# Will this change to a Trainium2 kernel pass its check?

The kernel runs 3 model parts in a row (sana, mpt1b, qwenmoe) on the 8 cores of one Trainium2 chip. It is written with Tile and Bass and kept as a source tree under src/, which a build step joins into one file. The check builds it, runs it in the instruction-level simulator with the race detector on, and compares the outputs with a reference. The source before the change passes.

## The change

~~~diff
--- a/src/common/arena.py
+++ b/src/common/arena.py
@@ -27,7 +27,7 @@
         for other, a, b, f, l in self.placed:
             assert hi <= a or b <= lo or last < f or l < first, f"{name} and {other} share bytes"
         self.placed.append((name, lo, hi, first, last))
-        self.made.append((self.nc.alloc_sbuf_tensor_at(name, list(shape), dtype, offset=self.base + lo), last))
+        self.made.append((self.nc.alloc_sbuf_tensor_at(name, list(shape), dtype, offset=self.base + lo), first, last))
         return self.made[-1][0]
 class Shelf:
     def __init__(self, arena, region, offset=0):
--- a/src/common/banks.py
+++ b/src/common/banks.py
@@ -4,6 +4,7 @@
     def __init__(self, nc, es, i):
         self.t = es.enter_context(nc.psum_tensor(f"bank{i}", [128, 512], F32))
         self.free = ()
+        self.used = False
     @property
     def f32(self):
         return self.t[:]
@@ -17,5 +18,6 @@
         bank = self.banks[self.i % len(self.banks)]
         self.i += 1
         wait(pe, *bank.free)
+        bank.used = True
         return bank
 
--- a/src/common/consts.py
+++ b/src/common/consts.py
@@ -7,7 +7,7 @@
     def __init__(self, e, shelf):
         nc, pool, dve = e.nc, e.pool, e.dve
         self.identf = shelf.put("identf", [P, P], F32, 0, 6)
-        self.ident = shelf.put("ident", [P, P], BF, 0, 6)
+        self.ident = shelf.put("ident", [P, P], BF, 0, 7)
         self.ones = shelf.put("ones", [P, P], BF, 0, 6)
         self.blocks = shelf.put("blocks", [P, P], F32, 0, 1)
         self.eps = shelf.put("eps", [P, 2], F32, 0, 6)
--- a/src/common/env.py
+++ b/src/common/env.py
@@ -15,6 +15,9 @@
         self.wide = Ring(banks[4:8])
         self.stream = Stream(tc)
         self.exchange = Exchange(tc)
-    def tensors(self, phase):
-        return [t[:] for t, last in self.arena.made if last >= phase] + [b.t[:] for b in self.banks]
+    def begin(self):
+        for bank in self.banks:
+            bank.used = False
+    def tensors(self, first, last):
+        return [t[:] for t, a, b in self.arena.made if a <= last and b >= first] + [b.t[:] for b in self.banks if b.used]
 
--- a/src/mpt1b/order.py
+++ b/src/mpt1b/order.py
@@ -4,7 +4,6 @@
     e, c, m = k.e, k.c, k.m
     Gm = prepare.make_G(e, m, k.more, "mpt1b_g_m", [m.G_read])
     down = lambda *pieces: [prepare.load_down(e, m, k.ins, i, [*k.free_sana, e.pe.at()]) for i in pieces]
-    keys = lambda *pieces: [qprep.load_keys(e, k.q, k.ins, i, [e.pe.at()]) for i in pieces]
     down(0, 1)
     QK, T, S, X, here, M, C, x2 = {}, {}, {}, {}, {}, {}, {}, {}
     def scored(t):
@@ -16,11 +15,11 @@
     for t in range(3):
         M[t] = columns.merged(e, c, m, t, x[t])
         QK[t] = qkv.queries_keys(e, c, m, t, x[t], k.gw_qkv, M[t], [lambda: scored(t - 1)] if t else [])
-        down(2 * t + 2) if t < 2 else keys(0)
+        down(2 * t + 2)
         qkv.values(e, m, t, M[t], [lambda: mixed(t - 1)] if t else [])
-        down(2 * t + 3) if t < 2 else keys(1)
+        down(2 * t + 3) if t < 2 else None
     scored(2)
-    down(6, 7)
+    down(7)
     gw = prepare.fold(e, m, "up", [Gm])
     def residual(t, *calls):
         y = attend.residual(e, m, t, k.p.y0[:, t + 1, 0:256], here[t], calls)
@@ -29,21 +28,22 @@
     residual(0)
     mixed(2)
     residual(1, lambda: send(0))
-    keys(2)
     residual(2, lambda: send(1))
-    keys(3)
     send(2)
     return x2, gw
 def first_tile(k, x2, gw):
     e, c, m, q = k.e, k.c, k.m, k.q
-    qprep.load_query(e, q, k.ins, [e.pe.at()])
+    for i in range(4):
+        qprep.load_keys(e, q, k.ins, i, [e.pe.at()])
+    qprep.load_query(e, q, k.ins, [])
     k.M = [columns.merged(e, c, m, 3, x2[0])]
-    k.H = {0: mlp.hidden(e, c, m, 0, x2[0], gw, k.M[0])}
+    H = mlp.hidden(e, c, m, 0, x2[0], gw, k.M[0])
     k.y0.send(k.p.y0_all, k.p.y0[:], [k.y0_made, x2[2]])
     qprep.load_weights(e, q, k.ins, [e.pe.at()])
     e.nc.scalar.preload_act_table_set(k.ROOTS)
     k.M += [columns.merged(e, c, m, 3 + t, x2[t]) for t in (1, 2)]
-    k.part = mlp.parts(e, m, 0, mlp.turned(e, c, m, 0, k.H[0]))
+    k.part = mlp.parts(e, m, 0, mlp.turned(e, c, m, 0, H))
+    k.H = [mlp.hidden(e, c, m, 1, x2[1], gw, k.M[1])]
     k.y0.finish()
 def last(k, t, here):
     y = mlp.summed(k.e, k.c, k.m, t, here)
--- a/src/mpt1b/plan.py
+++ b/src/mpt1b/plan.py
@@ -6,40 +6,39 @@
         a, self.mine = e.arena, mine
         self.w_qkv = a.place("mw_qkv", "M", 0, [P, KT, 3 * COLS], BF, 0, 3)
         self.w_o = a.place("mw_o", "M", 24576, [P, KT, COLS], BF, 0, 3)
-        self.w_up = a.place("mw_up", "D", 0, [P, KT, HIDDEN], BF, 1, 5)
+        self.w_up = a.place("mw_up", "D", 20736, [P, KT, HIDDEN], BF, 1, 5)
         self.w_down = a.place("mw_down", "E", 0, [P, HT, D], BF, 3, 6)
         self.xT = [a.place(f"mxT{t}", "XT", 4608 * (5 + t), [P, KT, P], BF, 3, 3) for t in range(TILES)]
-        self.x2T = [a.place(f"mx2T{t}", "XT", 4608 * (5 + t), [P, KT, P], BF, 4, 5 if t else 4) for t in range(TILES)]
+        self.x2T = [a.place(f"mx2T{t}", "XT", 4608 * (5 + t), [P, KT, P], BF, 4, 4 + t // 2) for t in range(TILES)]
         self.mixT = [a.place(f"mmixT{t}", "XT", 4608 * (1 + t), [P, KT, P], BF, 3, 3) for t in range(TILES)]
-        self.got = [a.place(f"mgot{t}", "XT", 4608 * (1 + t), [P, 8, COLS], BF, 4, 6 if t else 5) for t in range(TILES)]
-        self.y1_all = [a.place(f"y1_all{t}", "XT", 4608 * i, [P, 8, COLS], BF, 6 if t else 5, 6) for t, i in enumerate((5, 1, 7))]
+        self.got = [a.place(f"mgot{t}", "XT", 4608 * (1 + t), [P, 8, COLS], BF, 4, 5 + t) for t in range(TILES)]
+        self.y1_all = [a.place(f"y1_all{t}", "XT", 4608 * i, [P, 8, COLS], BF, 5 + t, 6 + t // 2) for t, i in enumerate((5, 1, 7))]
         self.part = [a.place(f"mpart{i}", "XT", 4608 * 4 * i, [P, D], BF, 4, 6) for i in range(2)]
-        s = Shelf(a, "D", 40960)
+        s, end = Shelf(a, "D", 8192), Shelf(a, "D", 53504)
         self.qkN = [s.put(f"mqkN{i}", [P, 2 * COLS], BF, 3, 3) for i in range(2)]
         self.vN = s.put("mvN", [P, TILES, COLS], BF, 3, 3)
         self.qkT = s.put("mqkT", [P, 4, T], BF, 3, 3)
         self.s = [s.put(f"ms{h}", [P, T], F32, 3, 3) for h in range(2)]
         self.p = [s.put(f"mp{h}", [P, T], BF, 3, 3) for h in range(2)]
-        self.pT = [s.put(f"mpT{h}", [P, T], BF, 3, 3) for h in range(2)]
-        self.bias = s.put("mbias", [P, 2, T], F32, 1, 3)
-        s = Shelf(a, "D", 40960)
+        self.bias = end.put("mbias", [P, 2, T], F32, 1, 3)
+        self.pT = [x.put(f"mpT{h}", [P, T], BF, 3, 3) for h, x in enumerate((s, end))]
+        self.gap, self.hide = (a.place(f"m{n}", "D", 8192 + at, [P, w], F32, 1, 1) for n, at, w in (("gap", 0, T), ("hide", 1536, P)))
+        s = Shelf(a, "D", 8192)
         self.hid = [s.put(f"mhid{i}", [P, HIDDEN], BF, 4, 6) for i in range(2)]
         self.hidT = [s.put(f"mhidT{i}", [P, HT, P], BF, 4, 6) for i in range(2)]
-        self.gap = a.place("mgap", "D", 40960, [P, T], F32, 1, 1)
-        self.hide = a.place("mhide", "D", 40960 + 1536, [P, P], F32, 1, 1)
         s = small
-        self.x2 = s.put("mx2", [P, TILES, COLS], F32, 3, 6)
-        self.y1 = s.put("my1", [P, TILES, COLS], BF, 5, 6)
+        self.x2 = s.put("mx2", [P, TILES, COLS], F32, 3, 7)
+        self.y1 = s.put("my1", [P, TILES, COLS], BF, 5, 7)
         self.xc = [s.put(f"mxc{i}", [P, COLS], BF, 2, 3) for i in range(2)]
         self.own = s.put("mown", [P, 2, COLS], BF, 0, 3)
         self.slope_bf = s.put("mslope_bf", [P, 2], BF, 0, 2)
         self.slope = s.put("mslope", [P, 4], F32, 0, 2)
         self.stat = [s.put(f"mstat{i}", [P, 8], F32, 2, 3) for i in range(2 * TILES)]
         self.stats = [s.put(f"mstats{i}", [P, 8, 8], F32, 2, 4) for i in range(2 * TILES)]
-        self.tmp = [s.put(f"mtmp{i}", [P, 8], F32, 2, 5 if i > TILES else 4) for i in range(2 * TILES)]
+        self.tmp = [s.put(f"mtmp{i}", [P, 8], F32, 2, 4 + i // 5) for i in range(2 * TILES)]
         self.red = [s.put(f"mred{h}", [P, 8], F32, 3, 3) for h in range(2)]
-        self.md = [s.put(f"mmd{i}", [P, P], BF, 0, 5 if i else 4) for i in range(TILES)]
-        self.rows = [s.put(f"mrows{i}", [P, P], BF, 2, 5 if i > TILES else 4) for i in range(2 * TILES)]
+        self.md = [s.put(f"mmd{i}", [P, P], BF, 0, 4 + i // 2) for i in range(TILES)]
+        self.rows = [s.put(f"mrows{i}", [P, P], BF, 2, 4 + i // 5) for i in range(2 * TILES)]
         self.G = s.put("mG", [P, 17, 32], BF, 0, 3)
         s = Shelf(a, "W", 24576)
         self.gw_qkv = s.put("mgw_qkv", [P, 3 * COLS], BF, 3, 3)
--- a/src/mpt1b/prepare.py
+++ b/src/mpt1b/prepare.py
@@ -12,9 +12,9 @@
     for i, n in enumerate("qkv"):
         e.stream.put(f"m_{n}", [rows_of(m.w_qkv[:, :, COLS * i:COLS * i + COLS], I[f"mpt1b_w_{n}"])])
     e.stream.put("m_o", [rows_of(m.w_o[:], I["mpt1b_w_o"])])
-def load_up(e, m, I, k, after):
-    m.up_loads.append(f"m_up{k}")
-    e.stream.put(m.up_loads[-1], [(m.w_up[:, i, :], I["mpt1b_w_up"][P * i:P * i + P, :]) for i in (2 * k, 2 * k + 1)], after)
+def load_up(e, m, I, first, last, after):
+    m.up_loads.append(f"m_up{first}")
+    e.stream.put(m.up_loads[-1], [(m.w_up[:, i, :], I["mpt1b_w_up"][P * i:P * i + P, :]) for i in range(first, last)], after)
 def load_down(e, m, I, k, after):
     m.down_loads.append(f"m_down{k}")
     e.stream.put(m.down_loads[-1], [(m.w_down[:, k, :], I["mpt1b_w_down"][P * k:P * k + P, :])], after)
--- a/src/qwenmoe/plan.py
+++ b/src/qwenmoe/plan.py
@@ -8,18 +8,19 @@
         self.w_q = a.place("qw_q", "W", 16384, [P, KT, COLS], BF, 4, 6)
         self.w_kv = a.place("qw_kv", "M", 0, [P, KT, 2, COLS], BF, 4, 6)
         self.vals = a.place("qvals", "M", 16384, [P, PAIRS, 2, P], BF, 5, 6)
-        self.w_o = a.place("qw_o", "D", 32768, [P, KT, COLS], BF, 1, 6)
+        self.w_o = a.place("qw_o", "D", 0, [P, KT, COLS], BF, 1, 6)
         s = Shelf(a, "W", 28160)
         self.b3 = s.put("qb3", [B, 3 * COLS], BF, 3, 6)
         self.cs = s.put("qcs", [B, 2, 64], BF, 3, 6)
-        s = Shelf(a, "D", 49152)
+        s = Shelf(a, "D", 16384)
         self.qkv = s.put("qqkv", [B, 3 * COLS], F32, 4, 6)
-        self.rot = s.put("qrot", [B, 4, 2, 64], F32, 4, 6)
-        self.sin = s.put("qsin", [B, 4, 2, 64], F32, 4, 6)
         self.mine = s.put("qmine", [P, 2, B], BF, 4, 6)
         self.xT = s.put("qxT", [P, KT, B], BF, 4, 6)
         self.mixT = s.put("qmixT", [P, KT, B], BF, 4, 6)
-        s = Shelf(a, "D")
+        s = Shelf(a, "D", 53504)
+        self.rot = s.put("qrot", [B, 4, 2, 64], F32, 4, 6)
+        self.sin = s.put("qsin", [B, 4, 2, 64], F32, 4, 6)
+        s = Shelf(a, "D", 20736)
         self.xg = s.put("qxg", [P, KT, B], BF, 6, 6)
         self.sq = s.put("qsq", [P, KT, B], BF, 6, 6)
         self.sc = s.put("qsc", [B, 2, S + 1], F32, 6, 6)
--- a/src/sana/loads.py
+++ b/src/sana/loads.py
@@ -12,20 +12,18 @@
 def matrix(dst, w, cols):
     rest = w[2048:2240, cols].rearrange("(p j) n -> j p n", j=2)
     return [(dst[:, 0:16, :], w[0:2048, cols].rearrange("(k p) n -> p k n", p=P)), *((dst[0:96, 16 + j, :], rest[j]) for j in range(2))]
-def split(dst, w, cuts):
-    return [x for cols, at, n in cuts.parts for x in matrix(dst[:, :, at:at + n], w, cols)]
-def mix_order(dst, w, cuts):
-    main, rest = [], []
-    for cols, at, n in cuts.parts:
-        d, v = dst[:, :, at:at + n], w[:, cols]
-        f = v[0:7 * HEADS, :].rearrange("(r f) n -> r f n", f=HEADS)
-        pairs = d[:, 0:14, :].rearrange("p (r j) n -> p r j n", j=2)
-        main += [(pairs[:, :, j, :], f[:, P * j:P * j + P, :].rearrange("r p n -> p r n")) for j in range(2)]
-        main += [(d[64:112, 14, :], v[2016:2064, :]), (d[112:128, 14, :], v[2064:2080, :]), (d[:, 15, :], v[2080:2208, :])]
-        for r in range(8):
-            first = HEADS * r + 256 if r < 7 else 2208
-            rest.append((d[16 * r:16 * r + 16, 16:18, :], v[first:first + 32, :].rearrange("(j p) n -> p j n", p=16)))
-    return main, rest
+def part(dst, w, cuts, i):
+    cols, at, n = cuts.parts[i]
+    return matrix(dst[:, :, at:at + n], w, cols)
+def mix_order(dst, w, cuts, i):
+    cols, at, n = cuts.parts[i]
+    d, v = dst[:, :, at:at + n], w[:, cols]
+    f = v[0:7 * HEADS, :].rearrange("(r f) n -> r f n", f=HEADS)
+    pairs = d[:, 0:14, :].rearrange("p (r j) n -> p r j n", j=2)
+    main = [(pairs[:, :, j, :], f[:, P * j:P * j + P, :].rearrange("r p n -> p r n")) for j in range(2)]
+    main += [(d[64:112, 14, :], v[2016:2064, :]), (d[112:128, 14, :], v[2064:2080, :]), (d[:, 15, :], v[2080:2208, :])]
+    first = [HEADS * r + 256 for r in range(7)] + [2208]
+    return main, [(d[16 * r:16 * r + 16, 16:18, :], v[x:x + 32, :].rearrange("(j p) n -> p j n", p=16)) for r, x in enumerate(first)]
 def row(dst, v, cuts):
     return [(dst[:, at:at + n], v[cols].unsqueeze(0).to_broadcast((dst.shape[0], n))) for cols, at, n in cuts.parts]
 def columns(dst, x, cuts):
--- a/src/sana/mlp.py
+++ b/src/sana/mlp.py
@@ -40,7 +40,7 @@
     return e.exchange.send(f"x2{t}", [stats, *spread(p, slot, p.xt[4 + t])], slot, [m, (e.dve, centred)])
 def fold_up(e, p, ready):
     nc = e.nc
-    e.stream.wait(nc.tensor, "s_mup")
+    e.stream.wait(nc.tensor, "s_mup", "s_mup_rest")
     wait(nc.tensor, *ready)
     bank = e.side.take(nc.tensor)
     out = bank.f32[:, 0:COLS]
@@ -73,7 +73,7 @@
     return e.exchange.send(f"hid{t}", spread(p, slot, p.xt[t]), slot, [m])
 def output(e, c, p, t, arrived, meanwhile=()):
     nc, v, src = e.nc, e.nc.vector, p.xt[t]
-    e.stream.wait(nc.tensor, "s_mdown")
+    e.stream.wait(nc.tensor, "s_mdown", "s_mdown_rest")
     wait(nc.tensor, arrived, p.one[t])
     bank = e.acc.take(nc.tensor)
     out = bank.f32[:, 0:COLS]
--- a/src/sana/order.py
+++ b/src/sana/order.py
@@ -15,7 +15,9 @@
     k.more.turn(e, c)
     G = prepare.make_G(e, p, k.more)
     ready(2), head("k", 2), head("v", 0), head("v", 1, lambda: ready(3))
+    mprep.load_up(e, m, k.ins, 0, 8, [(e.dve, N[3])])
     head("v", 2), head("k", 3), head("v", 3)
+    mprep.load_up(e, m, k.ins, 8, 16, [A["k", 3]])
     here = {}
     divided = lambda t: N.__setitem__(t, state.divided(e, p, t, [A["q", t], ksum]))
     turned = lambda t: qT.__setitem__(t, state.queries(e, c, p, t, N[t]))
@@ -37,19 +39,16 @@
     return here, lambda: mixed(3)
 def tail(k, here, mixed):
     e, c, p, m = k.e, k.c, k.p, k.m
-    up = lambda i: mprep.load_up(e, m, k.ins, i, [e.pe.at()])
     e.stream.wait(e.nc.vector, "s_xo", "m_own")
     C, x2, M, H, hid, x = {}, {}, {}, {}, {}, {}
     send = lambda t: x2.__setitem__(t, mlp.send_residual(e, c, p, t, C[t]))
     for t in range(4):
         C[t] = mlp.residual(e, c, p, t, here[t], [lambda: send(t - 1)] if t else [mixed])
-        up(t)
     k.alibi = mprep.alibi(e, m, k.phase0)
     M = {t: mlp.merged(e, c, p, t, x2[t]) for t in range(2)}
     sent = lambda t: hid.__setitem__(t, mlp.send_hidden(e, c, p, t, H[t]))
     for t in range(4):
         H[t] = mlp.hidden(e, c, p, t, x2[t], k.gw, M[t], [lambda: sent(t - 1)] if t else [lambda: send(3)])
-        up(4 + t)
         if t == 1:
             e.nc.scalar.preload_act_table_set(k.ROOTS)
             M |= {t: mlp.merged(e, c, p, t, x2[t]) for t in (2, 3)}
--- a/src/sana/plan.py
+++ b/src/sana/plan.py
@@ -4,9 +4,9 @@
 class Plan:
     def __init__(self, e, small):
         a = e.arena
-        self.w = {m: a.place(f"sw_{m}", "D", 10368 * i, [P, KT, HEADS], BF, 0, 0) for i, m in enumerate("kvq")}
-        self.x = a.place("sx", "D", 31104, [P, TILES, D], BF, 0, 0)
-        self.xn = [a.place(f"sxn{i}", "D", 49024 + 4480 * i, [P, D], BF, 0, 0) for i in range(2)]
+        self.w = {m: a.place(f"sw_{m}", "D", at, [P, KT, HEADS], BF, 0, 0) for m, at in (("q", 0), ("v", 10368), ("k", 47616))}
+        self.x = a.place("sx", "D", 20736, [P, TILES, D], BF, 0, 0)
+        self.xn = [a.place(f"sxn{i}", "D", 38656 + 4480 * i, [P, D], BF, 0, 0) for i in range(2)]
         self.w |= {m: a.place(f"sw_{m}", "W", 10080 * i, [P, KT, COLS], BF, 0, 2) for i, m in enumerate(("o", "mup", "mdown"))}
         self.xt = [a.place(f"xt{i}", "XT", 4608 * i, [P, KT, P], BF, 0, 2) for i in range(8)]
         s = Shelf(a, "E")
--- a/src/sana/prepare.py
+++ b/src/sana/prepare.py
@@ -1,6 +1,6 @@
 from src.common.consts import ALU
 from src.common.ticks import wait
-from src.sana.loads import Slices, columns, matrix, mix_order, row, split
+from src.sana.loads import Slices, columns, matrix, mix_order, part, row
 def first_loads(e, p, I, gains):
     nc, put = e.nc, e.stream.put
     cuts = e.cuts = Slices(nc, nc.sync)
@@ -11,18 +11,19 @@
     tile(0), gains.load(e, p.gain_rows, p.gain_ends, "sp"), tile(1), mat("k"), tile(2), mat("v"), tile(3), mat("q")
 def late_loads(e, p, I):
     zero = e.dve.mark(e.nc.vector.memset(p.w["o"][0:64, 14, :], 0.0))
-    main, _ = mix_order(p.w["o"], I["sana_w_o"], e.cuts)
-    e.stream.put("s_o", main, [(e.dve, zero)])
+    p.zero = e.dve, zero
+    e.stream.put("s_o", mix_order(p.w["o"], I["sana_w_o"], e.cuts, 0)[0], [p.zero])
     for m in ("mup", "mdown"):
-        bias = [(p.w[m][96:97, 16, at:at + n], I[f"sana_b_{m}"][cols].unsqueeze(0)) for cols, at, n in e.cuts.parts] if m == "mdown" else []
-        e.stream.put(f"s_{m}", split(p.w[m], I[f"sana_w_{m}"], e.cuts) + bias)
-def small_loads(e, p, I):
-    here = Slices(e.nc, e.nc.gpsimd)
-    put = lambda name, pairs: e.stream.put(name, pairs, queue="pool")
+        e.stream.put(f"s_{m}", part(p.w[m], I[f"sana_w_{m}"], e.cuts, 0))
+def small_loads(e, p, I, here):
+    put = lambda name, pairs, after=(): e.stream.put(name, pairs, after, queue="pool")
     put("s_b_out", [x for i, m in enumerate(("o", "mup")) for x in row(p.b_out[:, i, :], I[f"sana_b_{m}"], here)])
     put("s_xo", columns(p.xo, I["sana_x"], here) + row(p.gm[:], I["sana_g_m"], here))
-    put("s_o_rest", mix_order(p.w["o"], I["sana_w_o"], here)[1])
-    return here
+    (_, wide), (main, narrow) = (mix_order(p.w["o"], I["sana_w_o"], here, i) for i in range(2))
+    put("s_o_rest", main + wide + narrow, [p.zero])
+    put("s_mup_rest", part(p.w["mup"], I["sana_w_mup"], here, 1))
+    bias = [(p.w["mdown"][96:97, 16, at:at + n], I["sana_b_mdown"][cols].unsqueeze(0)) for cols, at, n in here.parts]
+    put("s_mdown_rest", part(p.w["mdown"], I["sana_w_mdown"], here, 1) + bias)
 def make_G(e, p, gains):
     g, pool = e.nc.gpsimd, e.pool
     g.memset(p.own[:], 1.0)
--- a/src/schedule.py
+++ b/src/schedule.py
@@ -9,6 +9,7 @@
 from src.qwenmoe import attend as qattend, order as qwenmoe, prepare as qprep, tokens
 from src.qwenmoe.plan import Plan as QwenPlan
 from src.sana import order as sana, prepare
+from src.sana.loads import Slices
 from src.sana.plan import Plan as SanaPlan
 FIRST = ("sana_g_a", "sana_b_a")
 MORE = ("sana_g_m", "sana_b_m", "mpt1b_g_a", "mpt1b_g_m", "qwenmoe_g_a")
@@ -29,7 +30,9 @@
         prepare.first_loads(e, p, ins, self.gains)
         self.more.load(e, p.more_rows, p.more_ends, "pool")
         prepare.late_loads(e, p, ins)
-        mprep.small_loads(e, self.m, ins, prepare.small_loads(e, p, ins))
+        here = Slices(e.nc, e.nc.gpsimd)
+        mprep.small_loads(e, self.m, ins, here)
+        prepare.small_loads(e, p, ins, here)
         mprep.load_attention(e, self.m, ins)
         prepare.clear(e, p)
         mprep.start(e, self.m)
@@ -39,24 +42,23 @@
     def second(self):
         e, c, m, q = self.e, self.c, self.m, self.q
         qprep.load_values(e, q, self.ins, [])
-        H = [mmlp.hidden(e, c, m, 1, self.x2[1], self.gw, self.M[1])]
         self.keys = [qprep.turn_keys(e, c, q, i) for i in range(8)][6:]
         x = tokens.handed_over(e, c, q, m.y1, mpt1b.last(self, 0, self.part))
-        H.append(mmlp.hidden(e, c, m, 2, self.x2[2], self.gw, self.M[2]))
+        self.H.append(mmlp.hidden(e, c, m, 2, self.x2[2], self.gw, self.M[2]))
         self.read = [e.pe.at()]
         e.nc.scalar.preload_act_table_set(self.ROOTS)
-        s = qwenmoe.Steps(self, x)
+        s, h = qwenmoe.Steps(self, x), mmlp.turned(e, c, m, 1, self.H[0])
         s.project()
-        h = mmlp.turned(e, c, m, 1, H[0])
-        here = [mmlp.parts(e, m, 1, h, [[], [s.query], [s.score], [s.soften]])]
-        h = mmlp.turned(e, c, m, 2, H[1])
-        here.append(mmlp.parts(e, m, 2, h, [[], [s.weigh], [s.mix], []]))
-        mpt1b.last(self, 1, here[0])
-        y = qattend.output(e, c, q, s.here)
-        self.y2.send(q.y2_all[:], q.y2[:], [y])
-        mpt1b.last(self, 2, here[1])
+        here = mmlp.parts(e, m, 1, h, [[], [s.query], [s.score], [s.soften]])
+        h = mmlp.turned(e, c, m, 2, self.H[1])
+        self.part = mmlp.parts(e, m, 2, h, [[], [s.weigh], [s.mix], []])
+        mpt1b.last(self, 1, here)
+        self.y2.send(q.y2_all[:], q.y2[:], [qattend.output(e, c, q, s.here)])
         self.y1.finish()
         self.y2.finish()
+    def third(self):
+        mpt1b.last(self, 2, self.part)
+        self.y1.finish()
         self.e.exchange.finish()
     def end(self, sem):
         nc = self.e.nc
@@ -76,11 +78,18 @@
                 part = k.p.y0_all[:, r - 1] if r else k.p.y0[:]
                 nc.sync.dma_start(out=y0[:, :, 256 * r:256 * r + 256], in_=part[:, :, 0:256])
                 nc.sync.dma_start(out=y0[:, :, 2048 + 24 * r:2072 + 24 * r], in_=part[:, :, 256:280])
-        done, end = {}, tc.alloc_semaphore("end")
+        y1 = lambda t: nc.sync.dma_start(out=outs[1][128 * t:128 * t + 128, :].rearrange("p (r n) -> p r n", r=8), in_=k.m.y1_all[t][:])
+        done, end = {}, tc.alloc_semaphore("end2")
         with tc.tile_critical(name="second", done=done):
+            k.e.begin()
             k.second()
-            done[end, k.end(end)] = k.e.tensors(5)
-        for t in range(3):
-            nc.sync.dma_start(out=outs[1][128 * t:128 * t + 128, :].rearrange("p (r n) -> p r n", r=8), in_=k.m.y1_all[t][:])
+            done[end, k.end(end)] = k.e.tensors(5, 6)
+        y1(0), y1(1)
         nc.sync.dma_start(out=outs[2][:, :].rearrange("p (r n) -> p r n", r=8), in_=k.q.y2_all[:])
+        done, end = {}, tc.alloc_semaphore("end3")
+        with tc.tile_critical(name="third", done=done):
+            k.e.begin()
+            k.third()
+            done[end, k.end(end)] = k.e.tensors(7, 7)
+        y1(2)
 
~~~

## Review

The change moves tiles in region D, splits the second critical section and reroutes loads. How does src/schedule.py order the first and second critical sections?

~~~text
$ cat -n src/schedule.py | sed -n '1,80p'
1	from contextlib import ExitStack
2	from src.common.arena import Shelf
3	from src.common.consts import Consts
4	from src.common.env import Env
5	from src.common.gains import Gains
6	from src.common.outputs import Home, Spread
7	from src.mpt1b import mlp as mmlp, order as mpt1b, prepare as mprep
8	from src.mpt1b.plan import Plan as MptPlan
9	from src.qwenmoe import attend as qattend, order as qwenmoe, prepare as qprep, tokens
10	from src.qwenmoe.plan import Plan as QwenPlan
11	from src.sana import order as sana, prepare
12	from src.sana.plan import Plan as SanaPlan
13	FIRST = ("sana_g_a", "sana_b_a")
14	MORE = ("sana_g_m", "sana_b_m", "mpt1b_g_a", "mpt1b_g_m", "qwenmoe_g_a")
15	class Stack:
16	    ROOTS = "natural_log_exp_and_others"
17	    def __init__(self, tc, es, ins):
18	        self.ins, self.e = ins, Env(tc, es)
19	        self.shelf = Shelf(self.e.arena, "S")
20	        self.y0, self.y1, self.y2 = Home(self.e, "y0"), Spread(self.e, "y1"), Spread(self.e, "y2")
21	    def start(self):
22	        e, ins = self.e, self.ins
23	        e.nc.scalar.preload_act_table_set(self.ROOTS)
24	        self.c = Consts(e, self.shelf)
25	        self.gains, self.more = (Gains(e, self.shelf, n, [(v, ins[v]) for v in vs], l) for n, vs, l in (("gains", FIRST, 0), ("more_gains", MORE, 6)))
26	        p = self.p = SanaPlan(e, self.shelf)
27	        self.m, self.q = MptPlan(e, self.shelf, p.mine), QwenPlan(e)
28	        self.q.ident16 = self.c.ident[0:16, 0:16]
29	        prepare.first_loads(e, p, ins, self.gains)
30	        self.more.load(e, p.more_rows, p.more_ends, "pool")
31	        prepare.late_loads(e, p, ins)
32	        mprep.small_loads(e, self.m, ins, prepare.small_loads(e, p, ins))
33	        mprep.load_attention(e, self.m, ins)
34	        prepare.clear(e, p)
35	        mprep.start(e, self.m)
36	    def first(self):
37	        self.x2, self.gw = mpt1b.attention(self, sana.tail(self, *sana.attention(self)))
38	        mpt1b.first_tile(self, self.x2, self.gw)
39	    def second(self):
40	        e, c, m, q = self.e, self.c, self.m, self.q
41	        qprep.load_values(e, q, self.ins, [])
42	        H = [mmlp.hidden(e, c, m, 1, self.x2[1], self.gw, self.M[1])]
43	        self.keys = [qprep.turn_keys(e, c, q, i) for i in range(8)][6:]
44	        x = tokens.handed_over(e, c, q, m.y1, mpt1b.last(self, 0, self.part))
45	        H.append(mmlp.hidden(e, c, m, 2, self.x2[2], self.gw, self.M[2]))
46	        self.read = [e.pe.at()]
47	        e.nc.scalar.preload_act_table_set(self.ROOTS)
48	        s = qwenmoe.Steps(self, x)
49	        s.project()
50	        h = mmlp.turned(e, c, m, 1, H[0])
51	        here = [mmlp.parts(e, m, 1, h, [[], [s.query], [s.score], [s.soften]])]
52	        h = mmlp.turned(e, c, m, 2, H[1])
53	        here.append(mmlp.parts(e, m, 2, h, [[], [s.weigh], [s.mix], []]))
54	        mpt1b.last(self, 1, here[0])
55	        y = qattend.output(e, c, q, s.here)
56	        self.y2.send(q.y2_all[:], q.y2[:], [y])
57	        mpt1b.last(self, 2, here[1])
58	        self.y1.finish()
59	        self.y2.finish()
60	        self.e.exchange.finish()
61	    def end(self, sem):
62	        nc = self.e.nc
63	        for engine in (nc.tensor, nc.scalar, nc.vector, nc.gpsimd, nc.sync):
64	            engine.drain().then_inc(sem, 1)
65	        return 5
66	def run(tc, ins, outs):
67	    nc = tc.nc
68	    with ExitStack() as es:
69	        k = Stack(tc, es, ins)
70	        with tc.tile_critical(name="first"):
71	            k.start()
72	            k.first()
73	        y0 = outs[0][:, :].rearrange("(t p) d -> p t d", p=128)
74	        with tc.If(nc.sync.partition_id() == 0):
75	            for r in range(8):
76	                part = k.p.y0_all[:, r - 1] if r else k.p.y0[:]
77	                nc.sync.dma_start(out=y0[:, :, 256 * r:256 * r + 256], in_=part[:, :, 0:256])
78	                nc.sync.dma_start(out=y0[:, :, 2048 + 24 * r:2072 + 24 * r], in_=part[:, :, 256:280])
79	        done, end = {}, tc.alloc_semaphore("end")
80	        with tc.tile_critical(name="second", done=done):
~~~

The change moves tiles in region D and keeps the first phase of each tile in arena.py. What does each line of arena.py hold?

~~~text
$ grep -rnE . src/common/arena.py
1:from concourse import mybir
2:REGIONS = {}
3:_top = 0
4:for _name, _bytes in (
5:    ("XT", 8 * 4608),
6:    ("D", 57984),
7:    ("W", 30240),
8:    ("M", 32768),
9:    ("E", 32768),
10:    ("S", 22112),
11:):
12:    REGIONS[_name] = (_top, _bytes)
13:    _top += _bytes
14:class Arena:
15:    def __init__(self, nc, es):
16:        self.nc, self.placed, self.made = nc, [], []
17:        self.base = -(-nc.sbuf_base // 32) * 32
18:        assert self.base + _top <= nc.sbuf_usable_end, (self.base, _top)
19:        es.enter_context(nc.sbuf_tensor("arena", [128, self.base + _top - nc.sbuf_base], mybir.dt.uint8))
20:    def place(self, name, region, offset, shape, dtype, first, last):
21:        size = mybir.dt.size(dtype)
22:        for n in shape[1:]:
23:            size *= n
24:        start, room = REGIONS[region]
25:        assert offset % 32 == 0 and offset + size <= room, (name, offset, size, room)
26:        lo, hi = start + offset, start + offset + size
27:        for other, a, b, f, l in self.placed:
28:            assert hi <= a or b <= lo or last < f or l < first, f"{name} and {other} share bytes"
29:        self.placed.append((name, lo, hi, first, last))
30:        self.made.append((self.nc.alloc_sbuf_tensor_at(name, list(shape), dtype, offset=self.base + lo), last))
31:        return self.made[-1][0]
32:class Shelf:
33:    def __init__(self, arena, region, offset=0):
34:        self.arena, self.region, self.offset = arena, region, offset
35:    def put(self, name, shape, dtype, first, last):
36:        t = self.arena.place(name, self.region, self.offset, shape, dtype, first, last)
37:        size = mybir.dt.size(dtype)
38:        for n in shape[1:]:
39:            size *= n
40:        self.offset += -(-size // 32) * 32
(41 lines in all)
~~~

Arena lines 25 to 28 check room and overlap by declared phase only, so a lifetime declared too short is not caught. Schedule.py lines 36 to 60 showed the old order, with y1 finished once at line 58; the change calls y1.finish twice. How do Home and Spread in outputs.py send and finish, and which semaphores do they wait on?

~~~text
$ grep -rnE . src/common/outputs.py
1:from concourse.replica_groups import get_cc_xor_peer_info
2:from src.common.ticks import Tick, wait
3:ENGINES, PIECES = 8, 4
4:def few(mask):
5:    bits = [i for i in range(16) if mask >> i & 1][:ENGINES]
6:    assert len(bits) == ENGINES
7:    return sum(1 << i for i in bits)
8:class Home:
9:    def __init__(self, e, name):
10:        self.e = e
11:        self.sent, self.arrive = Tick(e.tc, f"{name}_sent"), Tick(e.tc, f"{name}_here", fresh=True)
12:    def send(self, dst, src, ready):
13:        g = self.e.nc.gpsimd
14:        wait(g, *ready)
15:        for arm in g.switch_core_id(n=128):
16:            r = arm.logical % 8
17:            if r:
18:                peer = get_cc_xor_peer_info(arm.logical, r)
19:                for i in range(PIECES):
20:                    rows = slice(32 * ((i + r) % PIECES), 32 * ((i + r) % PIECES) + 32)
21:                    g.remote_dma(dst[rows, r - 1], src[rows], self.arrive.sem, self.sent.sem, peer.peer_pid, peer.peer_routing_id, few(peer.peer_dma_mask))
22:                g.sem_inc(self.arrive.sem, 7 * PIECES * ENGINES)
23:            else:
24:                g.sem_inc(self.sent.sem, PIECES * ENGINES)
25:        self.sent.n += PIECES * ENGINES
26:        self.arrive.n += 7 * PIECES * ENGINES
27:    def finish(self):
28:        wait(self.e.nc.gpsimd, self.arrive.at(), self.sent.at())
29:class Spread:
30:    def __init__(self, e, name):
31:        self.e = e
32:        self.sent, self.arrive = Tick(e.tc, f"{name}_sent"), Tick(e.tc, f"{name}_here", fresh=True)
33:    def send(self, dst, src, ready):
34:        g = self.e.nc.gpsimd
35:        wait(g, *ready)
36:        op = g.remote_dma_broadcast_einops(dst, src, remote_sem=self.arrive.sem, local_sem=self.sent.sem, repeat="R p n -> S p R n")
37:        self.arrive.n += op.ins.remote_sem_inc()
38:        self.sent.n += g.remote_dma_broadcast_local_sem_inc
39:    def finish(self):
40:        wait(self.e.nc.gpsimd, self.arrive.at(), self.sent.at())
~~~

Outputs.py lines 29 to 40 showed one arrive count shared by the three y1 sends; the change waits for two of them before a third send. Hazard named: a fast core's third send may meet a slow core's wait. The change also moves sw_q to D 0, sx to D 20736, sw_k to D 47616 and loads w_up early after N[3] and A of k,3. What runs in sana/order.py around those marks?

~~~text
$ cat -n src/sana/order.py | sed -n '1,68p'
1	from src.mpt1b import columns, prepare as mprep
2	from src.qwenmoe import prepare as qprep
3	from src.sana import inputs, mix, mlp, prepare, qkv, state
4	def attention(k):
5	    e, c, p, m = k.e, k.c, k.p, k.m
6	    T, A, qT, N = {}, {}, {}, {}
7	    head = lambda n, t, *calls: A.__setitem__((n, t), qkv.head_columns(e, c, p, n, t, T[t], calls))
8	    normed = lambda t: N.__setitem__(t, inputs.normed(e, c, p, t))
9	    def ready(t):
10	        T[t] = inputs.turned(e, c, p, k.gains, t, N[t])
11	        if t < 2:
12	            normed(t + 2)
13	    normed(0), k.gains.turn(e, c), normed(1)
14	    ready(0), ready(1), head("k", 0), head("k", 1)
15	    k.more.turn(e, c)
16	    G = prepare.make_G(e, p, k.more)
17	    ready(2), head("k", 2), head("v", 0), head("v", 1, lambda: ready(3))
18	    head("v", 2), head("k", 3), head("v", 3)
19	    here = {}
20	    divided = lambda t: N.__setitem__(t, state.divided(e, p, t, [A["q", t], ksum]))
21	    turned = lambda t: qT.__setitem__(t, state.queries(e, c, p, t, N[t]))
22	    mixed = lambda t: here.__setitem__(t, mix.mixed(e, p, t, [bd, qT[t]]))
23	    head("q", 0)
24	    bd, ksum = state.states(e, c, p, [A["k", 3], A["v", 3]])
25	    divided(0)
26	    head("q", 1, lambda: turned(0))
27	    divided(1)
28	    head("q", 2, lambda: mixed(0), lambda: turned(1))
29	    divided(2)
30	    head("q", 3, lambda: mixed(1), lambda: turned(2))
31	    divided(3)
32	    k.phase0 = [e.pe.at()]
33	    e.stream.wait(e.nc.tensor, "s_b_out")
34	    mixed(2)
35	    k.gw = mlp.fold_up(e, p, [G])
36	    turned(3)
37	    return here, lambda: mixed(3)
38	def tail(k, here, mixed):
39	    e, c, p, m = k.e, k.c, k.p, k.m
40	    up = lambda i: mprep.load_up(e, m, k.ins, i, [e.pe.at()])
41	    e.stream.wait(e.nc.vector, "s_xo", "m_own")
42	    C, x2, M, H, hid, x = {}, {}, {}, {}, {}, {}
43	    send = lambda t: x2.__setitem__(t, mlp.send_residual(e, c, p, t, C[t]))
44	    for t in range(4):
45	        C[t] = mlp.residual(e, c, p, t, here[t], [lambda: send(t - 1)] if t else [mixed])
46	        up(t)
47	    k.alibi = mprep.alibi(e, m, k.phase0)
48	    M = {t: mlp.merged(e, c, p, t, x2[t]) for t in range(2)}
49	    sent = lambda t: hid.__setitem__(t, mlp.send_hidden(e, c, p, t, H[t]))
50	    for t in range(4):
51	        H[t] = mlp.hidden(e, c, p, t, x2[t], k.gw, M[t], [lambda: sent(t - 1)] if t else [lambda: send(3)])
52	        up(4 + t)
53	        if t == 1:
54	            e.nc.scalar.preload_act_table_set(k.ROOTS)
55	            M |= {t: mlp.merged(e, c, p, t, x2[t]) for t in (2, 3)}
56	    qprep.load_out(e, k.q, k.ins, k.phase0)
57	    Ga = mprep.make_G(e, m, k.more, "mpt1b_g_a", [])
58	    gone = lambda t: x.__setitem__(t, columns.send(e, c, m, t, m.xT[t], C[t]))
59	    for t in range(4):
60	        y = mlp.output(e, c, p, t, hid[t], [lambda: gone(t - 2)] if t > 1 else [lambda: sent(3)] if t == 0 else [])
61	        if t > 0:
62	            C[t - 1] = columns.centred(e, m, t - 1, p.y0[:, t, 0:256], y)
63	    e.nc.scalar.preload_act_table_set(k.ROOTS)
64	    k.free_sana = [e.pe.at(), e.act.at(), e.dve.at(), *(s.at() for s in e.exchange.sent)]
65	    k.gw_qkv = mprep.fold(e, m, "qkv", [Ga])
66	    gone(2)
67	    k.y0_made = y
68	    return x
~~~

Hazard named: mw_up now covers D bytes 20736 to 53504, on top of sx, sxn and part of sw_k. Which lines of inputs.py read or write p.x and p.xn?

~~~text
$ grep -rnE . src/sana/inputs.py
1:from src.common.consts import ACT, ALU, P
2:from src.common.norm import roots
3:from src.common.ticks import wait
4:from src.sana.config import EPS_COL, KT, ROWS
5:def normed(e, c, p, t):
6:    nc, v, dve = e.nc, e.nc.vector, e.dve
7:    x, bn, tmp, xn = p.x[:, t, :], p.bn[t % 2], p.tmp[t], p.xn[t % 2]
8:    e.stream.wait(v, f"x{t}")
9:    for i in range(5):
10:        m = dve.mark(v.bn_stats(out=bn[:, i, :], in_=x[:, 448 * i:448 * i + 448]))
11:    wait(v, (dve, m))
12:    got = dve.mark(v.bn_aggr(out=tmp[:, 0:2], in_=bn[:].rearrange("p i s -> p (i s)")))
13:    wait(nc.scalar, (dve, got))
14:    root = roots(e, tmp[:, 1:2], c.eps[:, EPS_COL:EPS_COL + 1], tmp[:, 2:3], tmp[:, 3:4])
15:    wait(v, (e.act, root), p.xn_free[t % 2])
16:    return dve.mark(v.tensor_scalar(out=xn[:], in0=x, scalar1=tmp[:, 0:1], scalar2=tmp[:, 3:4], op0=ALU.subtract, op1=ALU.mult))
17:SHARES = ((0, 5, "act"), (5, 10, "act"), (10, KT, "dve"))
18:def turned(e, c, p, gains, t, ready):
19:    nc, pe, xn, out, marks = e.nc, e.nc.tensor, p.xn[t % 2], p.xt[4 + t], []
20:    wait(pe, (e.dve, ready))
21:    for lo, hi, who in SHARES:
22:        bank = e.wide.take(pe)
23:        for k in range(lo, hi):
24:            src = xn[:, P * k:P * k + P] if k < 16 else xn[:, 2048:2240].rearrange("p (f j) -> p f j", j=2)[:, :, k - 16]
25:            last = pe.transpose(bank.bf16[0:ROWS[k], P * (k - lo):P * (k - lo) + P], src, c.ident[:])
26:        eng, tick = (nc.scalar, e.act) if who == "act" else (nc.vector, e.dve)
27:        m = e.pe.mark(last)
28:        wait(eng, (e.pe, m), (e.dve, gains.made))
29:        for k in range(lo, hi):
30:            r = ROWS[k]
31:            o, i = out[0:r, k, :], bank.bf16[0:r, P * (k - lo):P * (k - lo) + P]
32:            g, b = gains.column("sana_g_a", k, r), gains.column("sana_b_a", k, r)
33:            if who == "act":
34:                last = nc.scalar.activation(out=o, in_=i, func=ACT.Identity, bias=b, scale=g)
35:            else:
36:                last = nc.vector.tensor_scalar(out=o, in0=i, scalar1=g, scalar2=b, op0=ALU.mult, op1=ALU.add)
37:        bank.free = ((tick, tick.mark(last)),)
38:        marks.append(bank.free[0])
39:    p.xn_free[t % 2] = (e.pe, m)
40:    return marks[1:]
~~~

The head matmuls read the three sw tiles. Which engines does sana/qkv.py use, and which mark does the head function return as A for k, q and v?

~~~text
$ grep -rnE . src/sana/qkv.py
1:from src.common.consts import ACT
2:from src.common.project import project
3:from src.common.ticks import wait
4:from src.sana.config import BIASED, HEADS
5:def head_columns(e, c, p, m, t, ready, meanwhile=()):
6:    nc, h = e.nc, p.xt[4 + t]
7:    dst = {"q": p.qN, "k": p.kN, "v": p.vN}[m][:, t, :]
8:    e.stream.wait(nc.tensor, f"s_{m}")
9:    wait(nc.tensor, *ready)
10:    bank = e.acc.take(nc.tensor)
11:    out = bank.f32[:, 0:HEADS]
12:    last = project(nc.tensor, out, lambda k: h[:, k, :], lambda k: p.w[m][:, k, :], BIASED, (), meanwhile)
13:    done = e.pe.mark(last)
14:    if m == "v":
15:        wait(nc.vector, (e.pe, done))
16:        mark = e.dve, e.dve.mark(nc.vector.tensor_copy(dst, out))
17:    else:
18:        wait(nc.scalar, (e.pe, done))
19:        mark = e.act, e.act.mark(nc.scalar.activation(out=dst, in_=out, func=ACT.Relu))
20:    bank.free = (mark,)
21:    return mark
~~~

Inputs.py line 16 ends reading p.x on the vector engine, which the N[3] wait follows. Inputs.py line 16 gives N[3], the mark that the first load waits for, and qkv.py line 21 gives A of k,3, the mark that the second load waits for. The y1 count hazard remains. What do docs say of remote semaphore increments, counts and unordered waits?

~~~text
$ grep -rnE 'SemaphoreRace|(remote|core).*(sem|count).*(increment|unordered|race|wait)' docs/trainium-docs
(library or docs, not printed)
~~~

The third section calls mpt1b.last with tile 2. Which tiles, banks and marks do hidden, turned, parts and summed in mpt1b/mlp.py use?

~~~text
$ cat -n src/mpt1b/mlp.py | sed -n '1,65p'
1	from src.common.consts import ACT, ALU
2	from src.common.project import project
3	from src.common.ticks import wait
4	from src.common.turn import turn
5	from src.mpt1b.columns import rows
6	from src.mpt1b.config import COLS, HT, ROWS, TILES
7	def hidden(e, c, m, t, arrived, gw, marks, meanwhile=()):
8	    nc, pe, s, r = e.nc, e.nc.tensor, e.nc.scalar, []
9	    i = TILES + t
10	    e.stream.wait(pe, *m.up_loads)
11	    wait(pe, arrived)
12	    for half in range(2):
13	        lo = 512 * half
14	        bank = e.acc.take(pe)
15	        def closing():
16	            wait(pe, gw, r[0])
17	            return [(m.rows[i][:], m.gw_up[:, lo:lo + 512])]
18	        last = project(pe, bank.f32, lambda k: m.x2T[t][:, k, :], lambda k: m.w_up[:, k, lo:lo + 512], ROWS, closing,
19	                       meanwhile if half else [lambda: r.append(rows(e, c, m, i, marks))])
20	        wait(s, (e.pe, e.pe.mark(last)), marks[1], m.hid_free[t % 2])
21	        k = e.act.mark(s.activation(out=m.hid[t % 2][:, lo:lo + 512], in_=bank.f32, func=ACT.Gelu_apprx_tanh, scale=m.tmp[i][:, 3:4]))
22	        bank.free = ((e.act, k),)
23	    return e.act, k
24	def turned(e, c, m, t, ready):
25	    hid = m.hid[t % 2]
26	    bank, mark = turn(e, c, [(hid[:, 128 * j:128 * j + 128], 128) for j in range(HT)], [ready])
27	    m.hid_free[t % 2] = mark
28	    v = e.nc.vector
29	    wait(v, mark, m.hidT_free[t % 2])
30	    k = e.dve.mark(v.tensor_copy(m.hidT[t % 2][:].rearrange("p j t -> p (j t)"), bank.bf16))
31	    bank.free = ((e.dve, k),)
32	    return e.dve, k
33	def parts(e, m, t, ready, between=((),) * 4):
34	    nc, pe = e.nc, e.nc.tensor
35	    e.stream.wait(pe, *m.down_loads)
36	    part, marks = m.part[t % 2], []
37	    wait(pe, ready)
38	    slot = e.exchange.slot()
39	    for n in range(4):
40	        for call in between[n]:
41	            call()
42	        bank = e.acc.take(pe)
43	        for k in range(HT):
44	            last = pe.matmul(bank.f32, m.hidT[t % 2][:, k, :], m.w_down[:, k, 512 * n:512 * n + 512], start=k == 0, stop=k == HT - 1)
45	        mark = e.pe.mark(last)
46	        eng, tick, copy = (nc.scalar, e.act, nc.scalar.copy) if n % 2 else (nc.vector, e.dve, nc.vector.tensor_copy)
47	        wait(eng, (e.pe, mark), m.part_free[t % 2])
48	        k = tick.mark(copy(part[:, 512 * n:512 * n + 512], bank.f32))
49	        bank.free = ((tick, k),)
50	        marks.append((tick, k))
51	    m.hidT_free[t % 2] = (e.pe, mark)
52	    here = e.exchange.send(f"part{t}", [(m.got[t][:], part[:], "rearrange", "R p (S n) -> S p R n")], slot, marks[2:])
53	    m.part_free[t % 2] = e.exchange.sent[slot].at()
54	    return here
55	def summed(e, c, m, t, arrived):
56	    nc, pe, v = e.nc, e.nc.tensor, e.nc.vector
57	    wait(pe, arrived)
58	    bank = e.acc.take(pe)
59	    out = bank.f32[:, 0:COLS]
60	    for r in range(8):
61	        last = pe.matmul(out, c.ident[:], m.got[t][:, r, :], start=r == 0, stop=r == 7)
62	    wait(v, (e.pe, e.pe.mark(last)))
63	    k = e.dve.mark(v.tensor_tensor(out=m.y1[:, t, :], in0=out, in1=m.x2[:, t, :], op=ALU.add))
64	    bank.free = ((e.dve, k),)
65	    return e.dve, k
~~~

Mlp.py lines 56 to 65 show summed touching ident, got[t], x2, y1 and an acc bank, so each with last phase 7 in the change is covered. What do last, first_tile and attention in mpt1b's order.py wait for, and where does y1 send?

~~~text
$ cat -n src/mpt1b/order.py | sed -n '1,51p'
1	from src.mpt1b import attend, columns, mlp, prepare, qkv
2	from src.qwenmoe import prepare as qprep
3	def attention(k, x):
4	    e, c, m = k.e, k.c, k.m
5	    Gm = prepare.make_G(e, m, k.more, "mpt1b_g_m", [m.G_read])
6	    down = lambda *pieces: [prepare.load_down(e, m, k.ins, i, [*k.free_sana, e.pe.at()]) for i in pieces]
7	    keys = lambda *pieces: [qprep.load_keys(e, k.q, k.ins, i, [e.pe.at()]) for i in pieces]
8	    down(0, 1)
9	    QK, T, S, X, here, M, C, x2 = {}, {}, {}, {}, {}, {}, {}, {}
10	    def scored(t):
11	        T[t] = qkv.turned(e, c, m, t, QK[t])
12	        S[t] = [attend.scores(e, m, t, h, [T[t], k.alibi]) for h in range(2)]
13	    def mixed(t):
14	        X[t] = [attend.turned(e, c, m, t, h, S[t][h]) for h in range(2)]
15	        here[t] = attend.mixed(e, c, m, t, X[t])
16	    for t in range(3):
17	        M[t] = columns.merged(e, c, m, t, x[t])
18	        QK[t] = qkv.queries_keys(e, c, m, t, x[t], k.gw_qkv, M[t], [lambda: scored(t - 1)] if t else [])
19	        down(2 * t + 2) if t < 2 else keys(0)
20	        qkv.values(e, m, t, M[t], [lambda: mixed(t - 1)] if t else [])
21	        down(2 * t + 3) if t < 2 else keys(1)
22	    scored(2)
23	    down(6, 7)
24	    gw = prepare.fold(e, m, "up", [Gm])
25	    def residual(t, *calls):
26	        y = attend.residual(e, m, t, k.p.y0[:, t + 1, 0:256], here[t], calls)
27	        C[t] = columns.centred(e, m, 3 + t, m.x2[:, t, :], y)
28	    send = lambda t: x2.__setitem__(t, columns.send(e, c, m, 3 + t, m.x2T[t], C[t]))
29	    residual(0)
30	    mixed(2)
31	    residual(1, lambda: send(0))
32	    keys(2)
33	    residual(2, lambda: send(1))
34	    keys(3)
35	    send(2)
36	    return x2, gw
37	def first_tile(k, x2, gw):
38	    e, c, m, q = k.e, k.c, k.m, k.q
39	    qprep.load_query(e, q, k.ins, [e.pe.at()])
40	    k.M = [columns.merged(e, c, m, 3, x2[0])]
41	    k.H = {0: mlp.hidden(e, c, m, 0, x2[0], gw, k.M[0])}
42	    k.y0.send(k.p.y0_all, k.p.y0[:], [k.y0_made, x2[2]])
43	    qprep.load_weights(e, q, k.ins, [e.pe.at()])
44	    e.nc.scalar.preload_act_table_set(k.ROOTS)
45	    k.M += [columns.merged(e, c, m, 3 + t, x2[t]) for t in (1, 2)]
46	    k.part = mlp.parts(e, m, 0, mlp.turned(e, c, m, 0, k.H[0]))
47	    k.y0.finish()
48	def last(k, t, here):
49	    y = mlp.summed(k.e, k.c, k.m, t, here)
50	    k.y1.send(k.m.y1_all[t][:], k.m.y1[:, t, :], [y])
51	    return y
~~~

The docs grep pointed to 02-tile.md line 180 for handshakes and sections. What does the page say there of a section's done list, of tensors outside it and of signals between cores?

~~~text
$ cat -n docs/trainium-docs/programming-models/02-tile.md | sed -n '150,190p'
(library or docs, not printed)
~~~

For a section with done=, 02-tile.md line 174 asks for a handshake in the body to order increments from other cores. The change places the phase 6 qwen tiles over mw_up, whose last reader should be hidden for tile 2. Which lines of src/qwenmoe wait on k.read before writing xg and sq?

~~~text
$ grep -rnE '\.read|arriv|\.y1|\.y2|q\.xg|q\.sq|q\.rot|q\.sin|exchange|def |finish' src/qwenmoe
src/qwenmoe/tokens.py:5:def handed_over(e, c, q, y1, ready):
src/qwenmoe/tokens.py:12:    slot = e.exchange.slot()
src/qwenmoe/tokens.py:13:    return e.exchange.send("qx", [(q.xT[:], q.mine[:], "repeat", "R p j b -> S p (R j) b")], slot, [(e.dve, k)])
src/qwenmoe/tokens.py:14:def scaled(e, c, q, gains, arrived, free):
src/qwenmoe/tokens.py:16:    wait(v, arrived, *free)
src/qwenmoe/tokens.py:17:    a = e.dve.mark(v.tensor_tensor(out=q.sq[:], in0=q.xT[:], in1=q.xT[:], op=ALU.mult))
src/qwenmoe/tokens.py:20:    k = e.dve.mark(v.tensor_tensor(out=q.xg[:], in0=q.xT[:], in1=g, op=ALU.mult))
src/qwenmoe/tokens.py:24:        last = nc.tensor.matmul(bank.f32[0:B, 0:1], q.sq[:, i, :], c.ones[:, 0:1], start=i == 0, stop=i == KT - 1)
src/qwenmoe/tokens.py:31:def projected(e, q, ready, root):
src/qwenmoe/tokens.py:39:            last = pe.matmul(out, q.xg[:, k, :], w(k), start=k == 0, stop=k == KT - 1)
src/qwenmoe/order.py:3:    def __init__(self, k, x):
src/qwenmoe/order.py:5:    def project(self):
src/qwenmoe/order.py:7:        ready, root = tokens.scaled(e, c, q, k.more, self.x, k.read)
src/qwenmoe/order.py:9:    def query(self):
src/qwenmoe/order.py:11:    def score(self):
src/qwenmoe/order.py:13:    def soften(self):
src/qwenmoe/order.py:16:    def weigh(self):
src/qwenmoe/order.py:18:    def mix(self):
src/qwenmoe/rope.py:5:def rotated(e, q, ready):
src/qwenmoe/rope.py:11:    v.tensor_tensor(out=flat(q.rot[:]), in0=flat(z), in1=cos, op=ALU.mult)
src/qwenmoe/rope.py:12:    k = dve.mark(v.tensor_tensor(out=flat(q.sin[:]), in0=flat(z), in1=sin, op=ALU.mult))
src/qwenmoe/rope.py:14:    v.tensor_tensor(out=q.rot[:, :, 0, :], in0=q.rot[:, :, 0, :], in1=q.sin[:, :, 1, :], op=ALU.subtract)
src/qwenmoe/rope.py:15:    return dve, dve.mark(v.tensor_tensor(out=q.rot[:, :, 1, :], in0=q.rot[:, :, 1, :], in1=q.sin[:, :, 0, :], op=ALU.add))
src/qwenmoe/rope.py:16:def own_score(e, q, ready):
src/qwenmoe/rope.py:18:    flat = q.rot[:].rearrange("b i a n -> b i (a n)")
src/qwenmoe/rope.py:21:    prod = q.sin[:].rearrange("b i a n -> b i (a n)")[:, 0:2, :]
src/qwenmoe/rope.py:24:def query(e, c, q):
src/qwenmoe/plan.py:5:    def __init__(self, e):
src/qwenmoe/plan.py:35:        self.y2 = s.put("qy2", [B, COLS], BF, 6, 6)
src/qwenmoe/plan.py:37:        self.y2_all = a.place("y2_all", "XT", 4608 * 6, [B, 8, COLS], BF, 6, 6)
src/qwenmoe/prepare.py:4:def rows_of(dst, w):
src/qwenmoe/prepare.py:6:def cache(dst, x):
src/qwenmoe/prepare.py:8:def load_keys(e, q, I, k, after):
src/qwenmoe/prepare.py:10:def load_query(e, q, I, after):
src/qwenmoe/prepare.py:14:def load_out(e, q, I, after):
src/qwenmoe/prepare.py:16:def load_weights(e, q, I, after):
src/qwenmoe/prepare.py:19:def load_values(e, q, I, after):
src/qwenmoe/prepare.py:21:def turn_keys(e, c, q, part):
src/qwenmoe/attend.py:5:def scores(e, q, keys, qT):
src/qwenmoe/attend.py:18:def turned_scores(e, c, q, ready):
(47 lines in all)
~~~

Order.py line 7 in src/qwenmoe hands k.read to scaled, and tokens.py line 16 waits it before sq and xg: closed. Still unread are columns.py and the detector's exact rule. Does the check report the y1 arrive count as a semaphore race?

## Verdict

1. The change moves D tiles, loads mw_up early, moves narrow columns to the pool queue, and splits off section third.
2. mw_up at D 20736 to 53504 covers sx, sxn and part of sw_k. Its first load waits for N[3] (inputs.py line 16), the last read of p.x; its second waits for A of k,3 (qkv.py lines 12 to 21), behind the transposes and k heads on PE. Closed.
3. sq and xg, now over mw_up, wait for k.read (tokens.py line 16). Closed.
4. third touches ident, got[2], x2, y1 and a taken bank (mpt1b/mlp.py lines 55 to 65) and sends to y1_all[2] (mpt1b/order.py line 50). These tiles are kept to phase 7, and the bank is listed through its used flag. Closed.
5. The y1 arrive count is one semaphore for three broadcasts (outputs.py lines 29 to 40). Before, one finish waited for all three. Now second waits for two broadcasts' worth, then third sends again. A core that has its own two rounds can send round three to a core that still lacks round two from a third core. The end semaphores are local, and no handshake lies between. That increment can meet the wait. This weighs most: likely reported as a semaphore race. columns.py and the detector's rule were not read.

Forecast: semaphore race.

## The check

~~~text
tile_stack_sana_mpt1b_qwenmoe.py: 39 modules, 1475 lines
E   concourse.bass_interp.WorkerRaceCondition: Worker process crashed during simulation: 1 (exit code 1), 2 (exit code 1), 3 (exit code 1), 4 (exit code 1), 5 (exit code 1), 6 (exit code 1), 7 (exit code 1), 8 (exit code 1)
E   Worker 1 raised bass_rust.SemaphoreRace: core 5 (I-4033) increments semaphore 124:y1_here from 34 to 36 and is ordered neither after Pool (I-4007)'s wait for it >= 32 nor after core 2 (I-3481) (incremented it to 2), core 3 (I-3481) (incremented it to 4), core 6 (I-3481) (incremented it to 6), core 5 (I-3481) (incremented it to 8), core 1 (I-3481) (incremented it to 10), core 0 (I-3481) (incremented it to 12), core 7 (I-3481) (incremented it to 14), core 4 (I-3481) (incremented it to 16), core 2 (I-3979) (incremented it to 18), core 4 (I-3979) (incremented it to 20), core 3 (I-3979) (incremented it to 22), core 7 (I-3979) (incremented it to 24), core 5 (I-3979) (incremented it to 26), core 1 (I-3979) (incremented it to 28), core 0 (I-3979) (incremented it to 30), core 6 (I-3979) (incremented it to 32), which that wait counted: on hardware it may land first and be what that wait saw instead.
E   (The other workers' errors are in this exception's `raised`, and on stderr.)
1 failed
~~~

## Finding the cause

The run answered yes: worker 1 raised SemaphoreRace on 124:y1_here, a third increment from core 5 against the wait for 32. Do the other workers in check.log name the same semaphore and the same wait, or another one?

~~~text
$ grep -rnE 'SemaphoreRace|RaceCondition|[Ww]arn|fresh' check.log
31:bass_rust.SemaphoreRace: core 5 (I-4033) increments semaphore 124:y1_here from 34 to 36 and is ordered neither after Pool (I-4007)'s wait for it >= 32 nor after core 2 (I-3481) (incremented it to 2), core 3 (I-3481) (incremented it to 4), core 6 (I-3481) (incremented it to 6), core 5 (I-3481) (incremented it to 8), 
47:bass_rust.SemaphoreRace: core 5 (I-4033) increments semaphore 124:y1_here from 34 to 36 and is ordered neither after Pool (I-4007)'s wait for it >= 32 nor after core 2 (I-3481) (incremented it to 2), core 3 (I-3481) (incremented it to 4), core 6 (I-3481) (incremented it to 6), core 5 (I-3481) (incremented it to 8), 
63:bass_rust.SemaphoreRace: core 5 (I-4033) increments semaphore 124:y1_here from 34 to 36 and is ordered neither after Pool (I-4007)'s wait for it >= 32 nor after core 3 (I-3481) (incremented it to 2), core 2 (I-3481) (incremented it to 4), core 6 (I-3481) (incremented it to 6), core 5 (I-3481) (incremented it to 8), 
79:bass_rust.SemaphoreRace: core 5 (I-4033) increments semaphore 124:y1_here from 34 to 36 and is ordered neither after Pool (I-4007)'s wait for it >= 32 nor after core 2 (I-3481) (incremented it to 2), core 3 (I-3481) (incremented it to 4), core 6 (I-3481) (incremented it to 6), core 5 (I-3481) (incremented it to 8), 
95:bass_rust.SemaphoreRace: core 5 (I-4033) increments semaphore 124:y1_here from 34 to 36 and is ordered neither after Pool (I-4007)'s wait for it >= 32 nor after core 6 (I-3481) (incremented it to 2), core 2 (I-3481) (incremented it to 4), core 3 (I-3481) (incremented it to 6), core 5 (I-3481) (incremented it to 8), 
111:bass_rust.SemaphoreRace: core 5 (I-4033) increments semaphore 124:y1_here from 34 to 36 and is ordered neither after Pool (I-4007)'s wait for it >= 32 nor after core 2 (I-3481) (incremented it to 2), core 3 (I-3481) (incremented it to 4), core 6 (I-3481) (incremented it to 6), core 1 (I-3481) (incremented it to 8),
127:bass_rust.SemaphoreRace: core 4 (I-4033) increments semaphore 124:y1_here from 34 to 36 and is ordered neither after Pool (I-4007)'s wait for it >= 32 nor after core 2 (I-3481) (incremented it to 2), core 3 (I-3481) (incremented it to 4), core 6 (I-3481) (incremented it to 6), core 5 (I-3481) (incremented it to 8),
143:bass_rust.SemaphoreRace: core 5 (I-4033) increments semaphore 124:y1_here from 34 to 36 and is ordered neither after Pool (I-4007)'s wait for it >= 32 nor after core 2 (I-3481) (incremented it to 2), core 3 (I-3481) (incremented it to 4), core 6 (I-3481) (incremented it to 6), core 5 (I-3481) (incremented it to 8),
157:E   concourse.bass_interp.WorkerRaceCondition: Worker process crashed during simulation: 1 (exit code 1), 2 (exit code 1), 3 (exit code 1), 4 (exit code 1), 5 (exit code 1), 6 (exit code 1), 7 (exit code 1), 8 (exit code 1)
[cut]
~~~

Worker 1's message names y1_here alone. Which lines of the changed src make, send or finish the y1 spread, so that a patch can name each of them?

~~~text
$ grep -rnE 'y1\.|self\.y1|Spread|k\.y1|\.finish\(|y0_here|def last|alloc_semaphore' src
src/mpt1b/order.py:47:    k.y0.finish()
src/mpt1b/order.py:48:def last(k, t, here):
src/mpt1b/order.py:50:    k.y1.send(k.m.y1_all[t][:], k.m.y1[:, t, :], [y])
src/mpt1b/plan.py:15:        self.y1_all = [a.place(f"y1_all{t}", "XT", 4608 * i, [P, 8, COLS], BF, 5 + t, 6 + t // 2) for t, i in enumerate((5, 1, 7))]
src/mpt1b/plan.py:31:        self.y1 = s.put("my1", [P, TILES, COLS], BF, 5, 7)
src/schedule.py:6:from src.common.outputs import Home, Spread
src/schedule.py:21:        self.y0, self.y1, self.y2 = Home(self.e, "y0"), Spread(self.e, "y1"), Spread(self.e, "y2")
src/schedule.py:57:        self.y1.finish()
src/schedule.py:58:        self.y2.finish()
src/schedule.py:61:        self.y1.finish()
src/schedule.py:62:        self.e.exchange.finish()
src/schedule.py:82:        done, end = {}, tc.alloc_semaphore("end2")
src/schedule.py:89:        done, end = {}, tc.alloc_semaphore("end3")
src/common/outputs.py:29:class Spread:
src/common/stream.py:6:        self.ring = [[tc.alloc_semaphore(f"{name}{i}"), 0] for i in range(depth)]
src/common/ticks.py:3:        self.sem, self.n = tc.alloc_semaphore(name, fresh=fresh), 0
~~~

All eight workers in check.log name 124:y1_here and the Pool wait for 32, with core 4 or 5 as the incrementer, so one cause is shown; lines 21, 57 and 61 of schedule.py and line 50 of order.py carry it. Does the check pass once the third send has its own spread?

The message names semaphore 124:y1_here: core 5, or core 4 for one worker, increments it from 34 to 36, and nothing orders that after Pool's wait for 32 or after all the increments which that wait counted. Each broadcast adds 8 cores times 2, so 16. The first two rounds make 32, and the finish at line 57 of schedule.py waits for it in the second section. The third round is sent by line 50 of mpt1b/order.py from the third section, on the same Spread. A core's own count of 32 says nothing of the counts of other cores, so its third increment may land on a core that still lacks round two. The change set this off by splitting one finish into lines 57 and 61.

~~~diff
--- a/src/mpt1b/order.py
+++ b/src/mpt1b/order.py
@@ -47,6 +47,7 @@
     k.y0.finish()
 def last(k, t, here):
     y = mlp.summed(k.e, k.c, k.m, t, here)
-    k.y1.send(k.m.y1_all[t][:], k.m.y1[:, t, :], [y])
+    spread = k.y1_end if t == 2 else k.y1
+    spread.send(k.m.y1_all[t][:], k.m.y1[:, t, :], [y])
     return y
 
--- a/src/schedule.py
+++ b/src/schedule.py
@@ -19,6 +19,7 @@
         self.ins, self.e = ins, Env(tc, es)
         self.shelf = Shelf(self.e.arena, "S")
         self.y0, self.y1, self.y2 = Home(self.e, "y0"), Spread(self.e, "y1"), Spread(self.e, "y2")
+        self.y1_end = Spread(self.e, "y1_end")
     def start(self):
         e, ins = self.e, self.ins
         e.nc.scalar.preload_act_table_set(self.ROOTS)
@@ -58,7 +59,7 @@
         self.y2.finish()
     def third(self):
         mpt1b.last(self, 2, self.part)
-        self.y1.finish()
+        self.y1_end.finish()
         self.e.exchange.finish()
     def end(self, sem):
         nc = self.e.nc
~~~

The y1_here semaphore will receive 32 in all, which the second section waits for, and y1_end_here will receive 16, which the third waits for. No wait is then short of its total, so the check most likely passes; a further fault behind the first one is possible, since the run ended early.

~~~text
tile_stack_sana_mpt1b_qwenmoe.py: 39 modules, 1477 lines
Relative error of output 0 in the simulator: 2.710e-03
Relative error of output 1 in the simulator: 4.012e-03
Relative error of output 2 in the simulator: 4.808e-03
1 passed
~~~

The fix was run again with one part left out at a time (lines of the changed kernel):
- src/mpt1b/order.py:50: needed; without it: E   concourse.bass_interp.WorkerRaceCondition: Worker process crashed during simulation: 1 (exit code 1), 2 (exit code 1), 3 (exit code 1), 4 (exit code 1), 5 (exit code 1), 6 (exit code 1), 7 (exit c
- src/schedule.py:22: needed; without it: E   AttributeError: 'schedule__Stack' object has no attribute 'y1_end'
- src/schedule.py:61: needed; without it: E   concourse.bass_interp.WorkerRaceCondition: Worker process crashed during simulation: 1 (exit code 1), 2 (exit code 1), 3 (exit code 1), 4 (exit code 1), 5 (exit code 1), 6 (exit code 1), 7 (exit c

## Why

The change split the single y1 finish in src/schedule.py: the second section waits for two broadcasts on y1_here, and the third section then sends tile 2 on the same Spread. The failed run names an increment of y1_here from 34 to 36 by core 5, ordered neither after Pool's wait for 32 nor after the increments which that wait counted. With a separate Spread, y1_end, for tile 2, the check passed. Leaving out either the new send or the new finish ended in a WorkerRaceCondition, printed without the kind of race or its semaphore.

In these runs, a finish counting two of the three broadcasts on one y1 Spread failed with the third sent behind it; one finish per y1 Spread, after all its sends, held before the change and after the patch.

Read before the verdict: src/schedule.py:1-80, src/sana/order.py:1-68, src/mpt1b/mlp.py:1-65, src/mpt1b/order.py:1-51, docs/trainium-docs/programming-models/02-tile.md:150-190.
